# Will this change to a Trainium2 kernel pass its check?

The kernel runs 3 model parts in a row (pythia1b, helium, granmoe) on the 8 cores of one Trainium2 chip. It is written with Tile and Bass and kept as a source tree under src/, which a build step joins into one file. The check builds it, runs it in the instruction-level simulator with the race detector on, and compares the outputs with a reference. The source before the change passes.

## The change

~~~diff
--- a/src/common/rows.py
+++ b/src/common/rows.py
@@ -1,21 +1,21 @@
 from src.common import evacuate, transpose
 from src.common.names import P
 Q = 96
-def turn_one(k, s, own, tensors, *marks):
+def turn_one(k, s, own, tensors, *marks, engine=None):
     bank = k.banks.next(s)
     done = transpose.into(k, bank, [(bank.b[0:Q, P * t:P * (t + 1)], own[:, Q * t:Q * (t + 1)]) for t in range(2)], P, *marks)
     for t, rows in enumerate(tensors):
-        s.frees(evacuate.copy(k, k.nc.vector, bank, done, rows[:, 0], bank.b[0:Q, P * t:P * (t + 1)]), rows)
+        s.frees(evacuate.copy(k, engine or k.nc.vector, bank, done, rows[:, 0], bank.b[0:Q, P * t:P * (t + 1)]), rows)
     s.frees(done, own)
 def send_one(k, tensors):
     k.x.send_home([rows[:] for rows in tensors], lambda r: [(rows[:, r], rows[:, 0]) for rows in tensors])
-def turn(k, s, own, which, rows, out, *marks):
+def turn(k, s, own, which, rows, out, *marks, engine=None):
     nc, n = k.nc, len(which)
     bank = k.banks.next(s)
     pairs = [(bank.b[0:Q, P * (n * t + i):P * (n * t + i + 1)], own[j][:, Q * t:Q * (t + 1)]) for t in range(2) for i, j in enumerate(which)]
     done = transpose.into(k, bank, pairs, P, *marks)
     src = bank.b[0:Q, 0:2 * P * n].rearrange("p (t f) -> p t f", t=2)
-    there = evacuate.copy(k, nc.vector, bank, done, out, src)
+    there = evacuate.copy(k, engine or nc.vector, bank, done, out, src)
     s.frees(done, *(own[j] for j in which))
     s.frees(there, rows)
 def send(k, dst, src):
--- a/src/helium/fold.py
+++ b/src/helium/fold.py
@@ -16,6 +16,14 @@
     s.frees(done, p.recv[j])
     s.frees(there, p.own[j], row)
     return there
+def tile_on_dve(k, s, j):
+    p, nc, acc, row = k.he, k.nc, k.py.acc[0], k.py.own[1][j]
+    first, m = fold.parts_on_dve(k, acc, p.recv[j])
+    m = k.dve.up(nc.vector.tensor_tensor(out=acc[:, 0, :], in0=acc[:, 0, :], in1=acc[:, 1, :], op=ALU.add), after=m)
+    there = k.dve.up(nc.vector.tensor_tensor(out=p.own[j][:], in0=acc[:, 0, :], in1=row[:], op=ALU.add), after=m)
+    s.frees(first, p.recv[j])
+    s.frees(there, p.own[j], row, acc)
+    return there
 def arrived(k, s):
     p = k.he
     s.frees(k.pool.up(k.nc.gpsimd.tensor_copy(out=p.seen[:], in_=p.recv[1][0:1, 0, 0:16])), p.seen, p.recv[1])
--- a/src/schedule.py
+++ b/src/schedule.py
@@ -21,7 +21,7 @@
     with tc.manual_schedule():
         setup.early(k)
         first_loads(k)
-        k.x = Exchange(k, [t[:] for t in targets] + [t[:, :, :, :] for t in (k.py.late_rows, k.he.all_rows)], 17)
+        k.x = Exchange(k, [t[:] for t in targets] + [t[:, :, :, :] for t in (k.py.late_rows, k.he.all_rows)], 18)
         first_rows(k)
         attention_and_late_rows(k)
         late_exchange(k)
@@ -79,7 +79,9 @@
         down.grid(k, s, LATE, EVEN)
     k.x.scatter_parts(p.recv[LATE][0][:], p.part[LATE][0][:])
     with Section(k) as s:
-        down.tiles(k, s, LATE, ODD)
+        wait(k.nc.sync, down.tiles(k, s, LATE, ODD[:1]))
+        k.stream.run(s, granmoe_load.cache(k, "v"), 2)
+        down.tiles(k, s, LATE, ODD[1:])
     k.x.scatter_parts(p.recv[LATE][1][:], p.part[LATE][1][:])
 def late_exchange(k):
     p = k.py
@@ -146,38 +148,41 @@
     scalar = k.nc.scalar
     with Section(k) as s:
         scalar.preload_act_table(ACT.Sqrt)
-        turned = keys.pairs(k, s, range(6))
-        early = fold.tile_on_dve(k, s, EARLY, 0)
+        turned = keys.pairs(k, s, range(4))
         helium_fold.last_rows(k, s)
-        turned += keys.pairs(k, s, range(6, 12))
-        rows.turn_one(k, s, p.own[EARLY][0], p.first_rows, early)
+        turned += keys.pairs(k, s, range(4, 12))
     k.x.send(k.gr.y1[:], he.own24[:], repeat="R p t -> S p R t")
     with Section(k) as s:
         helium_down.tiles(k, s, range(9, 16, 2))
     k.x.scatter_parts(he.recv[1][:], he.part[1][:])
-    rows.send_one(k, p.first_rows)
-    with Section(k) as s:
-        down.tiles(k, s, EARLY, ODD[4:5], scalar)
+    with Section(k) as s:
         h, squared = granmoe_norm.rows(k, s)
-        wait(k.nc.sync, h)
-        k.stream.run(s, granmoe_load.cache(k, "v"))
         root = granmoe_norm.root(k, s, squared)
         there = granmoe_project.emit(k, s, h, root)
-        down.tiles(k, s, EARLY, ODD[5:6], scalar)
+        down.tiles(k, s, EARLY, ODD[4:5], scalar)
         new, marks = granmoe_project.turn(k, s, there)
-        down.tiles(k, s, EARLY, ODD[6:], scalar)
+        early = fold.tile_on_dve(k, s, EARLY, 0)
+        folded = helium_fold.tile_on_dve(k, s, 0)
+        down.tiles(k, s, EARLY, ODD[5:], scalar)
+        rows.turn_one(k, s, p.own[EARLY][0], p.first_rows, early, engine=scalar)
         helium_fold.arrived(k, s)
+    rows.send_one(k, p.first_rows)
     k.x.scatter_parts(p.recv[EARLY][1][:], p.part[EARLY][1][:])
+    with Section(k) as s:
+        there = granmoe_scores.emit(k, s, turned, *marks)
+        rows.turn(k, s, he.own, (0,), he.rows, he.rows[:, :, 0, 0:128], folded, engine=scalar)
+    rows.send(k, he.all_rows[:, :, :, 0:128], he.rows[:, :, :, 0:128])
+    with Section(k) as s:
+        folded = helium_fold.tile(k, s, 1)
+        there = granmoe_mix.turn(k, s, there)
+        wait(k.nc.sync, there)
+        rows.turn(k, s, he.own, (1,), he.rows, he.rows[:, :, 0, 128:256], folded, engine=scalar)
+    rows.send(k, he.all_rows[:, :, :, 128:256], he.rows[:, :, :, 128:256])
     rows.store(k, [ENG.SP], [*rows.both(k.nc.sync, p.rows[LATE], p.late_rows, out[0][192:384, :]),
                             *rows.half(k.nc.sync, [t[:] for t in p.first_rows], out[0][0:192, :], 0)])
     with Section(k) as s:
-        there = granmoe_scores.emit(k, s, turned, *marks)
-        folded = [helium_fold.tile(k, s, j) for j in range(2)]
-        there = granmoe_mix.turn(k, s, there)
-        rows.turn(k, s, he.own, (0, 1), he.rows, he.rows[:, :, 0], *folded)
         there = granmoe_mix.values(k, s, [there, new])
         output.project(k, s, there)
-    rows.send(k, he.all_rows, he.rows)
     output.send(k)
     with Section(k) as s:
         folded = fold.tile(k, s, EARLY, 1)
@@ -186,7 +191,7 @@
 def ends(k):
     p = k.py
     with Section(k) as s:
-        warm.fill(k, s, 50)
+        warm.fill(k, s, 16)
         output.finish(k, s)
     k.nc.scalar.dma_start(out=k.outs[2][:, :], in_=k.gr.rows[:])
     seen(k)
~~~

## Review

The diff adds tile_on_dve to src/helium/fold.py, which borrows k.py.acc[0] and k.py.own[1][j] and calls fold.parts_on_dve. Where in src/ are acc, own, parts_on_dve and tile_on_dve defined and used, so that the shared memory and its other readers and writers can be listed?

~~~text
$ grep -rnE '\bacc\b|parts_on_dve|tile_on_dve|\bown\b' src
src/schedule.py:88:        fold.tile_on_dve(k, s, LATE, 0)
src/schedule.py:91:        fold.tile_on_dve(k, s, LATE, 1)
src/schedule.py:94:        k.x.gather_tiles(p.y[j][:], p.own[LATE][j][:])
src/schedule.py:117:                   10: lambda _: rows.turn(k, s, p.own[LATE], (0, 1), p.rows[LATE], p.rows[LATE][:, :, 0]),
src/schedule.py:150:        early = fold.tile_on_dve(k, s, EARLY, 0)
src/schedule.py:153:        rows.turn_one(k, s, p.own[EARLY][0], p.first_rows, early)
src/schedule.py:177:        rows.turn(k, s, he.own, (0, 1), he.rows, he.rows[:, :, 0], *folded)
src/schedule.py:184:        rows.turn(k, s, p.own[EARLY], (1,), p.rows[EARLY], p.rows[EARLY][:, :, 0], folded)
src/common/rows.py:4:def turn_one(k, s, own, tensors, *marks):
src/common/rows.py:6:    done = transpose.into(k, bank, [(bank.b[0:Q, P * t:P * (t + 1)], own[:, Q * t:Q * (t + 1)]) for t in range(2)], P, *marks)
src/common/rows.py:9:    s.frees(done, own)
src/common/rows.py:12:def turn(k, s, own, which, rows, out, *marks):
src/common/rows.py:15:    pairs = [(bank.b[0:Q, P * (n * t + i):P * (n * t + i + 1)], own[j][:, Q * t:Q * (t + 1)]) for t in range(2) for i, j in enumerate(which)]
src/common/rows.py:19:    s.frees(done, *(own[j] for j in which))
src/common/rows.py:29:def both(queue, own, rows, out):
src/common/rows.py:30:    n = own.shape[-1]
src/common/rows.py:31:    return [(queue, own[:, :, 0], out[:, 0:n]), (queue, rows[:, :, 1:8].rearrange("p t r f -> p t (r f)"), out[:, n:8 * n])]
src/common/fold.py:5:def parts_on_dve(k, acc, recv):
src/common/fold.py:7:    first = k.dve.up(nc.vector.tensor_tensor(out=acc[:], in0=recv[:, 0:4, :], in1=recv[:, 4:8, :], op=ALU.add))
src/common/fold.py:8:    return first, k.dve.up(nc.vector.tensor_tensor(out=acc[:, 0:2, :], in0=acc[:, 0:2, :], in1=acc[:, 2:4, :], op=ALU.add), after=first)
src/pythia1b/plan.py:49:        self.own = [[a("small", 6144 + 768 * (1 - h) + 384 * j, f"own{h}{j}", [P, HALF], BF, (5, 11)) for j in range(2)] for h in range(2)]
src/pythia1b/plan.py:51:        self.acc = [a("early", 29824, "acc0", [P, 4, HALF], F32, (10, 10)), a("early", 56320, "acc1", [P, 4, HALF], F32, (6, 6))]
src/pythia1b/fold.py:5:def tile_on_dve(k, s, half, j):
src/pythia1b/fold.py:7:    recv, out, acc = p.recv[half][j], p.own[half][j], p.acc[half]
src/pythia1b/fold.py:8:    wait(k.nc.vector, k.mark.get("acc"))
src/pythia1b/fold.py:9:    done, m = fold.parts_on_dve(k, acc, recv)
src/pythia1b/fold.py:10:    m = k.dve.up(nc.vector.tensor_tensor(out=acc[:, 0, :], in0=acc[:, 0, :], in1=acc[:, 1, :], op=ALU.add), after=m)
src/pythia1b/fold.py:11:    there = k.dve.up(nc.vector.scalar_tensor_tensor(out=out[:], in0=acc[:, 0, :], scalar=p.bias[:, j:j + 1], in1=p.xct[:, j, columns(half)], op0=ALU.add, op1=ALU.add), after=m)
src/pythia1b/fold.py:12:    k.mark["acc"] = there
src/pythia1b/fold.py:14:    s.frees(there, out, acc, p.bias, p.xct)
src/pythia1b/fold.py:19:    recv, out = p.recv[half][j], p.own[half][j]
src/pythia1b/rotary.py:12:    own = k.pool.up(nc.gpsimd.tensor_tensor(out=p.turn[:, 0, :], in0=t[0:TURNED, 0, :], in1=p.cos[:], op=ALU.mult))
src/pythia1b/rotary.py:15:    wait(nc.gpsimd, own, bank.free)
src/granmoe/mix.py:22:    own = k.use(k.ident)[0:ROWS, 0:ROWS].unsqueeze(2).to_broadcast([ROWS, ROWS, 2])
src/granmoe/mix.py:24:    bank.free = there = k.dve.up(nc.vector.tensor_tensor(out=pair(p.fresh[:]), in0=pair(bank.f[0:ROWS, at:at + N]), in1=own, op=ALU.mult))
src/build.py:24:    """Names that these statements bind in their own scope."""
src/build.py:67:        self.own = bound(n for n in self.tree.body if n not in self.drop)
src/build.py:71:        if name in self.own:
src/build.py:93:            if not local(n.id) and (n.id in self.own or n.id in self.names):
src/build.py:110:        if isinstance(n, (ast.FunctionDef, ast.AsyncFunctionDef, ast.ClassDef)) and not local(n.name) and n.name in self.own:
(54 lines in all)
~~~

The grep placed acc0 at 29824 of arena early in src/pythia1b/plan.py:51, and showed src/pythia1b/fold.py:8 waiting for k.mark acc before parts_on_dve; the new helium tile_on_dve in the diff has no such wait. Following plan.py:51: which other tensors of src/pythia1b/plan.py lie on bytes 29824 onward of early, and what are the last two numbers of each placement there?

~~~text
$ cat -n src/pythia1b/plan.py | sed -n '1,70p'
1	from src.common.names import BF, F32, P
2	from src.pythia1b.config import FF_TILES, HALF, K, Q, ROWS
3	class Plan:
4	    def __init__(self, k):
5	        a = k.arena.place
6	        self.w_k = a("early", 0, "w_k", [P, K, 256], BF, (0, 2))
7	        self.w_q = a("early", 8192, "w_q", [P, K, 256], BF, (0, 2))
8	        self.w_v = a("early", 16384, "w_v", [P, K, 256], BF, (0, 2))
9	        self.x = [a("early", 24576 + 4096 * i, f"x{i}", [P, 2048], BF, (0, 1)) for i in range(3)]
10	        self.xt = a("early", 36864, "xt", [P, K, ROWS], BF, (1, 2))
11	        self.ha = a("early", 49152, "ha", [P, K, ROWS + 2], BF, (1, 2))
12	        self.hm = a("hm", 0, "hm", [P, K, ROWS + 2], BF, (1, 6))
13	        self.w_o = a("mlp", 0, "w_o", [P, 2, 2048], BF, (0, 10))
14	        self.w_up = [a("mlp", 8192 * (1 + i), f"w_up{i}", [P, 4, 1024], BF, (0, 6)) for i in range(4)]
15	        self.w_down = [a("mlp", 8192 * (5 + i), f"w_down{i}", [P, 2, 2048], BF, (0, 10)) for i in range(4)]
16	        self.stats = a("att", 14208, "stats", [P, 2, 4, 6], F32, (1, 2))
17	        self.sums = a("att", 14400, "sums", [P, 2], F32, (1, 2))
18	        self.junk = a("att", 5376, "junk", [P, 2048], BF, (1, 1))
19	        self.mv = a("att", 14496, "mv", [P, 2, 3], F32, (1, 2))
20	        self.var = a("att", 14528, "var", [P, 2, 2], F32, (1, 2))
21	        self.split = a("att", 14560, "split", [P, 2, 2, 3], BF, (1, 2))
22	        self.mean = a("part", 6144, "mean_bc", [P, ROWS], F32, (2, 8))
23	        self.root = a("part", 7680, "root_bc", [P, ROWS], F32, (2, 8))
24	        self.tmp = [a("part", 9216 + 1536 * i, f"tmp{i}", [P, ROWS], F32, (2, 2)) for i in range(2)]
25	        self.pre = [a("part", 9216 + 768 * i, f"pre{i}", [P, HALF], F32, (3, 8)) for i in range(4)]
26	        self.folded = a("const", 1632, "folded", [P, 14, 2], F32, (2, 6))
27	        self.up_bias = a("const", 1760, "up_bias", [P, FF_TILES, 2], F32, (2, 6))
28	        self.soft = a("const", 1536, "soft", [Q, 4, 4], F32, (3, 4))
29	        self.bias = a("const", 1600, "bias_od", [P, 2], F32, (0, 11))
30	        self.xc = a("att", 2304, "xc", [P, 3, 256], BF, (1, 6))
31	        self.angle_rows = a("att", 1536, "angle_rows", [Q, 2, P], BF, (0, 1))
32	        self.angles = a("part", 2048, "angles", [Q, 4, 4, 32], BF, (0, 2))
33	        self.xct = a("att", 0, "xct", [P, 2, ROWS], BF, (0, 11))
34	        self.cos = a("att", 3840, "cos", [64, ROWS], BF, (0, 2))
35	        self.sin = a("att", 4608, "sin", [64, ROWS], BF, (0, 2))
36	        self.k = a("att", 5376, "k", [P, 2, ROWS], BF, (2, 4))
37	        self.q = a("att", 6912, "q", [P, 2, ROWS], BF, (2, 4))
38	        self.v = a("att", 8448, "v", [P, 3, 256], BF, (2, 4))
39	        self.vt = a("part", 0, "vt", [P, 2, ROWS], BF, (2, 4))
40	        self.turn = a("att", 9984, "turn", [64, 2, ROWS], F32, (2, 2))
41	        self.p = [a("att", 9984 + 768 * i, f"p{i}", [Q, ROWS], BF, (3, 4)) for i in range(4)]
42	        self.pt = [a("att", 3840, "pt_early", [P, 2, HALF], BF, (4, 4)), a("att", 13056, "pt_late", [P, 3, HALF], BF, (4, 4))]
43	        self.mix = [a("att", 1536, "mix_early", [P, 2, HALF], BF, (4, 10)), a("att", 4608, "mix_late", [P, 2, HALF], BF, (4, 5))]
44	        self.hid = [[a("hid", 3072 * (1 - h) + 384 * f, f"hid{h}{f}", [P, HALF], BF, (4, 5) if h else (6, 10)) for f in range(FF_TILES)] for h in range(2)]
45	        self.part = [[a("part", at + 3072 * j, f"part{h}{j}", [P, 8, HALF], BF, life) for j in range(2)] for h, (at, life) in enumerate(((6144, (8.5, 11)), (0, (5, 6))))]
46	        self.recv = [None, [a("late", 3072 * j, f"recv1{j}", [P, 8, HALF], BF, (0, 6)) for j in range(2)]]
47	        self.recv[0] = [a(*at, f"recv0{j}", [P, 8, HALF], BF, life) for j, (at, life) in enumerate(((("att", 2304), (7, 11)), (("mlp", 24576), (10, 11))))]
48	        self.y = [a("late", 6144 + 3072 * j, f"y{j}", [P, 8, HALF], BF, (0, 10)) for j in range(2)]
49	        self.own = [[a("small", 6144 + 768 * (1 - h) + 384 * j, f"own{h}{j}", [P, HALF], BF, (5, 11)) for j in range(2)] for h in range(2)]
50	        self.seen = a("const", 1824, "seen", [1, 16], BF, (0, 1))
51	        self.acc = [a("early", 29824, "acc0", [P, 4, HALF], F32, (10, 10)), a("early", 56320, "acc1", [P, 4, HALF], F32, (6, 6))]
52	        self.first_rows = [a(*at, f"first_rows{t}", [Q, 8, P], BF, (10, 11)) for t, at in enumerate((("mlp", 38912), ("small", 384)))]
53	        self.rows = [a("mlp", 20480, "rows01", [Q, 2, 8, P], BF, (10, 11)), a("small", 8448, "rows1", [Q, 2, 1, 256], BF, (6, 11))]
54	        self.late_rows = k.nc.dram_tensor("late_rows", [Q, 2, 8, 256], BF)
~~~

The same grep showed parts_on_dve writing all of acc at src/common/fold.py:7 with no after argument. Following k.dve.up from src/common/fold.py:7-8: where are up, use, wait and the mark table defined?

~~~text
$ grep -rnE 'def (up|use|wait|run|frees|next|send|send_home|scatter_parts|gather_tiles|a|place|cache)\b|k\.mark\b|mark =|^class |"(early|small)"' src
src/schedule.py:16:def run(tc, ins, outs):
src/schedule.py:40:        wait(k.nc.gpsimd, k.mark["x", 2])
src/schedule.py:47:                k.mark[name, i] = mark
src/schedule.py:72:        s.frees(k.mark["scores"], p.q, p.k)
src/schedule.py:135:    wait(k.nc.tensor, k.mark["hid", EARLY, 7])
src/schedule.py:141:        k.mark["weights", 8 + 4 * half] = marks[2 * half:2 * half + 2]
src/common/arena.py:6:    "small": 12064,
src/common/arena.py:8:    "early": 61504,
src/common/arena.py:15:class Arena:
src/common/arena.py:28:    def place(self, region, at, name, shape, dtype, phases):
src/common/banks.py:2:class Bank:
src/common/banks.py:8:class Banks:
src/common/banks.py:11:    def next(self, section):
src/common/stream.py:3:class Stream:
src/common/stream.py:11:        mark = self.lanes[len(self.marks) % LANES].up(queue.dma_start(out=dst, in_=src), by=16)
src/common/stream.py:17:            mark = count.up(queue.dma_start(out=dst, in_=src), by=16)
src/common/stream.py:20:    def run(self, s, loads, depth=LANES):
src/common/order.py:1:class Count:
src/common/order.py:7:    def up(self, inst, after=None, by=1):
src/common/order.py:19:def wait(engine, *marks):
src/common/order.py:25:class Section:
src/common/order.py:37:    def frees(self, mark, *tensors):
src/common/setup.py:5:def place(k):
src/common/rows.py:21:def send(k, dst, src):
src/common/vectors.py:6:class Vectors:
src/common/matmul.py:10:class Grid:
src/common/exchange.py:6:class Exchange:
src/common/exchange.py:14:    def send(self, dst, src, **pattern):
src/common/exchange.py:19:    def scatter_parts(self, dst, src):
src/common/exchange.py:21:    def gather_tiles(self, dst, src):
src/common/exchange.py:23:    def send_home(self, whole, pairs):
src/common/kernel.py:6:class Kernel:
src/common/kernel.py:15:        self.mark = {}
src/common/kernel.py:19:    def use(self, constant):
src/pythia1b/mix.py:12:    done = transpose.into(k, bank, pairs, Q, k.mark["p", 2 * half], k.mark["p", 2 * half + 1])
src/pythia1b/mix.py:21:    k.mark["pt", half] = there
src/pythia1b/mix.py:27:        done = matmul.group(k, bank, bank.f[:, 0:HALF], pairs, k.mark["pt", half], k.mark["values"])
src/pythia1b/mix.py:29:    k.mark["mix", half] = there
src/pythia1b/norm.py:24:    k.mark["xt", i, h] = evacuate.copy(k, reader, bank, done, p.xt[:, 8 * h:8 * h + 8, i * P:(i + 1) * P], bank.b.rearrange("p (c t) -> p c t", c=8))
src/pythia1b/project.py:11:    wait(engine, *(k.mark["xt", i, c // 8] for i in range(3)))
(112 lines in all)
~~~

plan.py:51 gives acc0 phases (10, 10), so its life may end before another early tile begins, and the second search pointed to wait, Count.up and Section.frees in src/common/order.py. Hazards so far: acc0 rewritten without k.mark acc, acc0 bytes shared, dropped row waits, queue order. From that search: what do up without after, wait and frees really order?

~~~text
$ cat -n src/common/order.py | sed -n '1,60p'
1	class Count:
2	    def __init__(self, tc, name):
3	        self.name, self.sem = name, tc.alloc_semaphore(name)
4	        self.n = 0
5	        self.entry = 0
6	        self.seen = {}
7	    def up(self, inst, after=None, by=1):
8	        if after is not None and after[1] > after[0].entry:
9	            inst.wait_op(after[0].sem, after[1] - after[0].entry, "sem-ge")
10	        inst.then_inc(self.sem, by)
11	        self.n += by
12	        return self, self.n
13	def flat(marks):
14	    for mark in marks:
15	        if isinstance(mark, list):
16	            yield from flat(mark)
17	        elif mark is not None:
18	            yield mark
19	def wait(engine, *marks):
20	    for mark in flat(marks):
21	        count, value = mark
22	        if value > count.entry and value > count.seen.get(engine, 0):
23	            engine.wait_ge(count.sem, value - count.entry)
24	            count.seen[engine] = value
25	class Section:
26	    def __init__(self, k):
27	        self.k, self.done, self.last, self.constants = k, {}, {}, {}
28	    def __enter__(self):
29	        for count in self.k.counts:
30	            count.entry = count.n
31	            count.seen = {}
32	        self.guard = self.k.tc.tile_critical(done=self.done)
33	        self.guard.__enter__()
34	        self.banks = {}
35	        self.k.section = self
36	        return self
37	    def frees(self, mark, *tensors):
38	        count, value = mark
39	        assert value > count.entry, "a mark from before this section"
40	        for t in tensors:
41	            before = self.last.get((t.name, count.name))
42	            self.last[t.name, count.name] = (count, max(value, before[1] if before else 0), t)
43	    def __exit__(self, *exc):
44	        if exc[0] is None:
45	            for bank in self.banks.values():
46	                for mark in flat([bank.free]):
47	                    if mark[1] > mark[0].entry:
48	                        self.frees(mark, bank.tensor)
49	            for count, value, t in self.last.values():
50	                self.done.setdefault((count.sem, value - count.entry), []).append(t[:])
51	            for count in self.k.counts:
52	                if count.n > count.entry:
53	                    self.done.setdefault((count.sem, count.n - count.entry), [])
54	            if self.done:
55	                self.done[next(iter(self.done))].extend(t[:] for t in self.constants.values())
56	            self.k.section = None
57	        return self.guard.__exit__(*exc)
~~~

order.py:7-12 shows that up without after adds no wait, and order.py:19-24 that wait is the helper that adds one inside a section. Following the missing wait before parts_on_dve: do the docs say whether two instructions of one engine that touch the same bytes, a read and then an overwrite, count as ordered for the race detector?

~~~text
$ grep -rnE '[Ss]ame engine|same-engine|one engine|program order|WAR|in order\b|write.after.read|pipelin' docs
(library or docs, not printed)
~~~

The docs search pointed to docs/trainium-docs/engines/02-vector-engine.md:313-325: with relaxed ordering and no semaphore between two consecutive vector instructions, the drain does not secure a read after a write, but those lines did not show the case of an overwrite after a read. Following that open case: what do the libraries say the race detector treats as ordered inside one engine?

~~~text
$ grep -rnE '[Rr]ace.?(detect|cond|check)|detect_race|happens.before|relaxed.order|same.engine|in-order (engine|issue)|WAR\b' lib/concourse
(library or docs, not printed)
~~~

The library search pointed to lib/concourse/race_detector.pyi:2, the stub of the detector, and did not itself state the order inside an engine. The acc0 question stays open: does the documentation in that stub say how an engine's own read followed by its own write to the same bytes is judged?

~~~text
$ cat -n lib/concourse/race_detector.pyi | sed -n '1,80p'
(library or docs, not printed)
~~~

The stub adds that accesses of two engines to the same 32-partition quadrant of a PSUM bank need an order, but did not show how one engine's read then overwrite is judged; acc0 stays open. Following the diff's hunks in src/schedule.py: do the two old LATE folds at lines 88 and 91 share a section, making the mark acc wait real?

~~~text
$ cat -n src/schedule.py | sed -n '76,155p'
76	    rotation.emit(k)
77	    granmoe_mix.halves(k)
78	    with Section(k) as s:
79	        down.grid(k, s, LATE, EVEN)
80	    k.x.scatter_parts(p.recv[LATE][0][:], p.part[LATE][0][:])
81	    with Section(k) as s:
82	        down.tiles(k, s, LATE, ODD)
83	    k.x.scatter_parts(p.recv[LATE][1][:], p.part[LATE][1][:])
84	def late_exchange(k):
85	    p = k.py
86	    with Section(k) as s:
87	        first = up.product(k, s, EARLY, 0)
88	        fold.tile_on_dve(k, s, LATE, 0)
89	        up.finish(k, s, EARLY, 0, *first)
90	        up.tiles(k, s, EARLY, (1, 2))
91	        fold.tile_on_dve(k, s, LATE, 1)
92	        up.tiles(k, s, EARLY, (3, 4, 5))
93	    for j in range(2):
94	        k.x.gather_tiles(p.y[j][:], p.own[LATE][j][:])
95	def helium(k):
96	    nc, p = k.nc, k.py
97	    with Section(k) as s:
98	        more = [(k, s, EARLY, f, *up.product(k, s, EARLY, f)) for f in (6, 7)]
99	        done = more[1][-1]
100	        gains = helium_norm.gains(k, s, 0, range(2))
101	        for one in more:
102	            up.finish(*one)
103	        gains += helium_norm.gains(k, s, 0, range(2, 8))
104	        odd_weights(k, s, gains[0], done)
105	        nc.scalar.preload_act_table(ACT.Sqrt)
106	        wait(nc.scalar, done)
107	        totals = [helium_norm.squares(k, s, 0)]
108	        keys.pad(k, s)
109	        k.stream.run(s, granmoe_load.cache(k, "k", 6) + granmoe_load.projections(k), 4)
110	        def odd_rows(_):
111	            gains.extend(helium_norm.gains(k, s, 1))
112	            totals.append(helium_norm.squares(k, s, 1, totals[0]))
113	        between = {5: lambda _: early_tile(k, s, 0),
114	                   6: lambda _: early_tile(k, s, 1),
115	                   7: odd_rows,
116	                   8: lambda _: early_tile(k, s, 2),
117	                   10: lambda _: rows.turn(k, s, p.own[LATE], (0, 1), p.rows[LATE], p.rows[LATE][:, :, 0]),
118	                   11: lambda _: early_tile(k, s, 3),
119	                   12: lambda _: totals.append(helium_norm.root(k, s, totals[1]))}
120	        made = gate.products(k, s, gains, between)
121	        gate.finish(k, s, made, totals[2])
122	    rows.send(k, p.late_rows, p.rows[LATE])
123	    with Section(k) as s:
124	        down.tiles(k, s, EARLY, EVEN[4:], nc.scalar)
125	    k.x.scatter_parts(p.recv[EARLY][0][:], p.part[EARLY][0][:])
126	    with Section(k) as s:
127	        down.tiles(k, s, EARLY, ODD[:4], nc.scalar)
128	        helium_down.grid(k, s)
129	    k.x.scatter_parts(k.he.recv24[:], k.he.part24[:])
130	    with Section(k) as s:
131	        helium_down.tiles(k, s, range(8, 16, 2))
132	        output.zeros(k, s)
133	    k.x.scatter_parts(k.he.recv[0][:], k.he.part[0][:])
134	def early_tile(k, s, j):
135	    wait(k.nc.tensor, k.mark["hid", EARLY, 7])
136	    down.tiles(k, s, EARLY, EVEN[j:j + 1], k.nc.scalar)
137	def odd_weights(k, s, here, up_done):
138	    wait(k.nc.sync, here)
139	    marks = k.stream.run(s, helium_load.gate_up(k, 1))
140	    for half in range(2):
141	        k.mark["weights", 8 + 4 * half] = marks[2 * half:2 * half + 2]
142	    wait(k.nc.sync, up_done)
143	    k.stream.run(s, helium_load.down(k) + granmoe_load.output(k))
144	def granmoe(k):
145	    p, he, out = k.py, k.he, k.outs
146	    scalar = k.nc.scalar
147	    with Section(k) as s:
148	        scalar.preload_act_table(ACT.Sqrt)
149	        turned = keys.pairs(k, s, range(6))
150	        early = fold.tile_on_dve(k, s, EARLY, 0)
151	        helium_fold.last_rows(k, s)
152	        turned += keys.pairs(k, s, range(6, 12))
153	        rows.turn_one(k, s, p.own[EARLY][0], p.first_rows, early)
154	    k.x.send(k.gr.y1[:], he.own24[:], repeat="R p t -> S p R t")
155	    with Section(k) as s:
~~~

schedule.py:86-92 shows both old LATE folds in one section, so the mark acc wait there was live. Two hazards from the diff stay open: the v cache load moved from granmoe's section to a LATE section near line 82, and the early fold moved after granmoe_project.turn. From plan.py:51: which tensors share arena early, and where does cache v lie?

~~~text
$ grep -rnE 'a\("early"|\bcache\b|phases|EARLY_AT|"(v|vc|v_cache|cache_v)"|kv_|\bcaches?\b' src
src/schedule.py:109:        k.stream.run(s, granmoe_load.cache(k, "k", 6) + granmoe_load.projections(k), 4)
src/schedule.py:163:        k.stream.run(s, granmoe_load.cache(k, "v"))
src/common/arena.py:28:    def place(self, region, at, name, shape, dtype, phases):
src/common/arena.py:36:                assert phases[0] > life[1] or life[0] > phases[1], f"{name} {phases} meets {other} {life}"
src/common/arena.py:37:        self.placed.append((name, lo, lo + size, phases))
src/pythia1b/plan.py:6:        self.w_k = a("early", 0, "w_k", [P, K, 256], BF, (0, 2))
src/pythia1b/plan.py:7:        self.w_q = a("early", 8192, "w_q", [P, K, 256], BF, (0, 2))
src/pythia1b/plan.py:8:        self.w_v = a("early", 16384, "w_v", [P, K, 256], BF, (0, 2))
src/pythia1b/plan.py:9:        self.x = [a("early", 24576 + 4096 * i, f"x{i}", [P, 2048], BF, (0, 1)) for i in range(3)]
src/pythia1b/plan.py:10:        self.xt = a("early", 36864, "xt", [P, K, ROWS], BF, (1, 2))
src/pythia1b/plan.py:11:        self.ha = a("early", 49152, "ha", [P, K, ROWS + 2], BF, (1, 2))
src/pythia1b/plan.py:38:        self.v = a("att", 8448, "v", [P, 3, 256], BF, (2, 4))
src/pythia1b/plan.py:51:        self.acc = [a("early", 29824, "acc0", [P, 4, HALF], F32, (10, 10)), a("early", 56320, "acc1", [P, 4, HALF], F32, (6, 6))]
src/granmoe/plan.py:17:        self.kt = a("early", 0, "g_kt", [P, PAIRS, KEYS], BF, (9, 10))
src/granmoe/plan.py:19:        self.sq = a("early", 14720, "g_sq", [P, K, ROWS], BF, (10, 10))
src/granmoe/plan.py:20:        self.h = a("early", 15104, "g_h", [P, K, ROWS], BF, (10, 10))
src/granmoe/plan.py:21:        self.root = a("early", 15488, "g_root", [P, ROWS], F32, (10, 10))
src/granmoe/plan.py:22:        self.qkv = a("early", 15584, "g_qkv", [P, 2, ROWS], BF, (10, 10))
src/granmoe/plan.py:23:        self.qb = a("early", 15680, "g_qb", [P, PAIRS * 52], BF, (10, 10))
src/granmoe/plan.py:24:        self.vn = a("early", 21152, "g_vn", [ROWS, P], BF, (10, 10))
src/granmoe/plan.py:25:        self.p = a("early", 21440, "g_p", [48, KEYS], BF, (10, 10))
src/granmoe/plan.py:26:        self.fresh = a("early", 17728, "g_fresh", [ROWS, 48], BF, (10, 10))
src/granmoe/plan.py:27:        self.pt = a("early", 20672, "g_pt", [P, RUN, 48], BF, (10, 10))
src/granmoe/plan.py:28:        self.mix = a("early", 18016, "g_mix", [P, 2, ROWS], BF, (10, 10))
src/granmoe/plan.py:29:        self.y2 = a("early", 18112, "g_y2", [P, K, ROWS], BF, (11, 11))
src/granmoe/plan.py:30:        self.rows = a("early", 18496, "g_rows", [ROWS, 1024], BF, (11, 11))
src/granmoe/plan.py:31:        self.soft = a("early", 20544, "g_soft", [48, 4], F32, (10, 10))
src/granmoe/plan.py:32:        self.diagonal = a("early", 20576, "g_diagonal", [48, 48], BF, (10, 10))
src/granmoe/load.py:13:def cache(k, which, n=3):
src/helium/plan.py:6:        self.w_gate = [a("early", 28160 * j, f"w_gate{j}", [P, 8, UNITS], BF, (3, 8)) for j in range(2)]
src/helium/plan.py:7:        self.w_up = [a("early", 28160 * j + 14080, f"h_w_up{j}", [P, 8, UNITS], BF, (3, 8)) for j in range(2)]
src/helium/plan.py:10:        self.g = [a("early", 56320 + 768 * i, f"g{i}", [P, ROWS], F32, (8, 8)) for i in range(2)]
src/helium/plan.py:11:        self.u = [a("early", 57856 + 768 * i, f"u{i}", [P, ROWS], F32, (8, 8)) for i in range(2)]
src/helium/plan.py:12:        self.root = a("early", 59392, "root", [P, ROWS], F32, (8, 8))
src/helium/plan.py:23:        self.acc24 = a("early", 23040, "h_acc24", [P, 4, n], F32, (9, 10))
~~~

Above g_p in phase 10 the list showed acc0 and h_acc24 (23040) in early, arena.py:36 asserts that lives sharing bytes do not meet, and the placement of cache v is not among those lines. The decisive point remains the unguarded overwrite of acc0 after the early fold's read. Do the docs name, near semaphore, overwrite or hazard, the rule for consecutive instructions of one engine?

~~~text
$ grep -rnE 'does not make a same-engine|[Ww]rite-after-read|WAR (hazard|race|dep)|\bWAW\b|overwrit(e|es|ing) .*(engine|semaphore|read)|race detector.*(engine|order|read)|RAW/|anti-dep' docs
(library or docs, not printed)
~~~

The search did not show how one engine's overwrite after its own read is judged; it again pointed to docs/trainium-docs/engines/02-vector-engine.md:325, cut off in print, on consecutive vector instructions without a semaphore. Does the rest of that passage and its neighbours limit the danger to a read after a write, or extend it to a shared scratch tile like acc0?

~~~text
$ cat -n docs/trainium-docs/engines/02-vector-engine.md | sed -n '311,332p'
(library or docs, not printed)
~~~

Lines 311-326 said that, under the conditions noted above, the drain does not protect a read after a write, and did not extend or deny that for an overwrite after a read; line 313 pointed to the section at line 331. Does that section let the helium fold's first write reach acc0 while the early fold's last add still reads it? The placement of cache v stays unread.

~~~text
$ cat -n docs/trainium-docs/engines/02-vector-engine.md | sed -n '331,375p'
(library or docs, not printed)
~~~

Section 331-357 was not found to settle acc0: by start quadrants it holds some vector instructions until the earlier ones end, and what it says of a wait added by Tile, except in tile_critical (opened at order.py:32), concerns its hang pairs. Is the unguarded overwrite of acc0 reported as a race? The placement of cache v and the Exchange count of 18 remain unread and open.

## Verdict

1. The change runs pythia's early fold and a new helium tile_on_dve back to back in one Section; both use k.py.acc[0] (plan.py:51).
2. The two old LATE folds share a Section too (schedule.py:86-92). There src/pythia1b/fold.py:8 waits for k.mark acc, set at line 12, before parts_on_dve rewrites acc.
3. The early fold's last add (line 11) reads acc[:, 0, :]. The new helium function then calls parts_on_dve, whose first add (src/common/fold.py:7) writes all of acc and carries no after. Before that write the diff adds no wait on k.mark acc or on early; order.py:7-12 adds none itself. Section opens tile_critical (order.py:32), so Tile likely adds no wait between the two folds inside it.
4. The earlier adds are covered: each after mark, and the wait on m in line 11, precede the new write. The read in line 11 is the uncovered one. The lines read do not state how the detector judges an overwrite after a read on one engine; the deliberate wait in line 8 makes a report likely.
5. Bytes: arena.py:36 asserts that lives sharing bytes do not meet, and acc0 has phase 10, as the granmoe scratch does.
6. Open: the early load of cache v, whose placement was not read, the Exchange count 18, and the scalar evacuations' banks. They weigh less than step 3.
Result: data race on acc0.

Forecast: data race.

## The check

~~~text
tile_stack_pythia1b_helium_granmoe.py: 49 modules, 1663 lines
E   concourse.bass_interp.WorkerRaceCondition: Worker process crashed during simulation: 1 (exit code 1), 2 (exit code 1), 3 (exit code 1), 4 (exit code 1), 5 (exit code 1), 6 (exit code 1), 7 (exit code 1), 8 (exit code 1)
E   Worker 1 raised bass_rust.RaceCondition: Single-core race (core 0)
E   WRITE(timed_kernel/acc0_189) without proper synchronization with prior op READ(timed_kernel/acc0_189) which is DVE instruction #232, but this WRITE is only synchronized with DVE instructions through #231.
E   Prior Instruction I-2777 : DVE TensorScalarPtr wait:S[dve]>=227 out=[dt.bfloat16@timed_kernel/own00_184_set:[[192, 128], [1, 192]]] in=[dt.float32@timed_kernel/acc0_189_set:[[768, 128], [1, 192]], dt.float32@timed_kernel/bias_od_138_set:[[2, 128], [1, 1]], dt.bfloat16@timed_kernel/xct_142_set:[[768, 128], [1, 192]]] op0=AluOpType.add reverse0=False op1=AluOpType.add reverse1=False apply_transpose=False is_tensor_scalar_addr=False is_scalar_tensor_tensor=True is_tensor_tensor_scan=False negate_second_output=False  update:S[dve]++1 layer=timed_kernel
E   Current Instruction I-2778 : DVE TensorTensor wait:S[DMAHOSTGEN0_88]>=48 out=[dt.float32@timed_kernel/acc0_189_set:[[768, 128], [1, 768]]] in=[dt.bfloat16@timed_kernel/h_recv0_224_set:[[1536, 128], [1, 768]], dt.bfloat16@timed_kernel/h_recv0_224_set+768:[[1536, 128], [1, 768]]] op=AluOpType.add  update:S[dve]++1 layer=timed_kernel
E   Prior READ AP: PhysicalAccessPattern(ap=[[768, 128], [1, 192]], offset=0, dtype=dt.float32, dynamic_ap_info=None, memref='timed_kernel/acc0_189', memsetref='timed_kernel/acc0_189_set', shape_register=None, bass_ap=None)
E   Current WRITE AP: PhysicalAccessPattern(ap=[[768, 128], [1, 768]], offset=0, dtype=dt.float32, dynamic_ap_info=None, memref='timed_kernel/acc0_189', memsetref='timed_kernel/acc0_189_set', shape_register=None, bass_ap=None)
E   Shadow view of prior READ:1775
E   Shadow view of current WRITE:1771
E   Prior Instruction Traceback:
E     File "test_sim_stack_pythia1b_helium_granmoe.py", line 1161, in test_tile_stack_pythia1b_helium_granmoe
E       _rtest()
E     File "test_sim_stack_pythia1b_helium_granmoe.py", line 867, in test_tile_stack_pythia1b_helium_granmoe
E       _ret = tile_stack_pythia1b_helium_granmoe_kernel(tc, ins, outs)
E     File "src/main.py:15, in tile_stack_pythia1b_helium_granmoe_kernel
E       schedule__run(tc, ins, outs)
E     File "src/schedule.py:29, in schedule__run
E       schedule__granmoe(k)
E     File "src/schedule.py:164, in schedule__granmoe
E       early = pythia1b_fold__tile_on_dve(k, s, pythia1b_config__EARLY, 0)
E     File "src/pythia1b/fold.py:11, in pythia1b_fold__tile_on_dve
E       there = k.dve.up(nc.vector.scalar_tensor_tensor(out=out[:], in0=acc[:, 0, :], scalar=p.bias[:, j:j + 1], in1=p.xct[:, j, pythia1b_config__columns(half)], op0=common_names__ALU.add, op1=common_names__ALU.add), after=m)
E   Current Instruction Traceback:
E     File "test_sim_stack_pythia1b_helium_granmoe.py", line 1161, in test_tile_stack_pythia1b_helium_granmoe
E       _rtest()
E     File "test_sim_stack_pythia1b_helium_granmoe.py", line 867, in test_tile_stack_pythia1b_helium_granmoe
E       _ret = tile_stack_pythia1b_helium_granmoe_kernel(tc, ins, outs)
E     File "src/main.py:15, in tile_stack_pythia1b_helium_granmoe_kernel
E       schedule__run(tc, ins, outs)
E     File "src/schedule.py:29, in schedule__run
E       schedule__granmoe(k)
E     File "src/schedule.py:165, in schedule__granmoe
E       folded = helium_fold__tile_on_dve(k, s, 0)
E     File "src/helium/fold.py:21, in helium_fold__tile_on_dve
E       first, m = common_fold__parts_on_dve(k, acc, p.recv[j])
E     File "src/common/fold.py:7, in common_fold__parts_on_dve
E       first = k.dve.up(nc.vector.tensor_tensor(out=acc[:], in0=recv[:, 0:4, :], in1=recv[:, 4:8, :], op=common_names__ALU.add))
E   caused by RuntimeError: in instruction I-2778: OpDebugInfo(OpDebugInfoData { op_name: None, tensorizer_id: None, filename: Some("tile_stack_pythia1b_helium_granmoe.py"), lineno: Some(682), bass_funcname: Some("common_fold__parts_on_dve"), kernel_name: Some("test_tile_stack_pythia1b_helium_granmoe:timed_kernel"), 
E   (The other workers' errors are in this exception's `raised`, and on stderr.)
1 failed
~~~

## Finding the cause

The check answered the question: instruction #232 on DVE reads acc0 at src/pythia1b/fold.py:11, and the write from src/helium/fold.py:21 is synchronised only through #231. Following that traceback to src/helium/fold.py: which names does the file import, and where does tile_on_dve take acc before its first add?

~~~text
$ cat -n src/helium/fold.py | sed -n '1,45p'
1	from src.common import evacuate, fold
2	from src.common.names import ALU
3	from src.helium.config import ROWS
4	def last_rows(k, s):
5	    p, nc, acc = k.he, k.nc, k.he.acc24
6	    first, m = fold.parts_on_dve(k, acc, p.recv24)
7	    there = k.dve.up(nc.vector.tensor_tensor(out=p.own24[:], in0=acc[:, 0, :], in1=acc[:, 1, :], op=ALU.add), after=m)
8	    s.frees(first, p.recv24)
9	    s.frees(there, p.own24, acc)
10	def tile(k, s, j):
11	    p = k.he
12	    bank = k.banks.next(s)
13	    done = fold.parts(k, bank, bank.f[:, 0:ROWS], [p.recv[j][:, r, :] for r in range(8)])
14	    row = k.py.own[1][j]
15	    there = evacuate.add_tensor(k, bank, done, p.own[j][:], bank.f[:, 0:ROWS], row[:])
16	    s.frees(done, p.recv[j])
17	    s.frees(there, p.own[j], row)
18	    return there
19	def tile_on_dve(k, s, j):
20	    p, nc, acc, row = k.he, k.nc, k.py.acc[0], k.py.own[1][j]
21	    first, m = fold.parts_on_dve(k, acc, p.recv[j])
22	    m = k.dve.up(nc.vector.tensor_tensor(out=acc[:, 0, :], in0=acc[:, 0, :], in1=acc[:, 1, :], op=ALU.add), after=m)
23	    there = k.dve.up(nc.vector.tensor_tensor(out=p.own[j][:], in0=acc[:, 0, :], in1=row[:], op=ALU.add), after=m)
24	    s.frees(first, p.recv[j])
25	    s.frees(there, p.own[j], row, acc)
26	    return there
27	def arrived(k, s):
28	    p = k.he
29	    s.frees(k.pool.up(k.nc.gpsimd.tensor_copy(out=p.seen[:], in_=p.recv[1][0:1, 0, 0:16])), p.seen, p.recv[1])
~~~

The traceback names src/pythia1b/fold.py:11 as the earlier read of acc0. To see how the mark acc is set and waited for beside it: which lines of that file import wait, wait for k.mark acc and store it?

~~~text
$ cat -n src/pythia1b/fold.py | sed -n '1,28p'
1	from src.common import evacuate, fold
2	from src.common.names import ALU
3	from src.common.order import wait
4	from src.pythia1b.config import HALF, columns
5	def tile_on_dve(k, s, half, j):
6	    nc, p = k.nc, k.py
7	    recv, out, acc = p.recv[half][j], p.own[half][j], p.acc[half]
8	    wait(k.nc.vector, k.mark.get("acc"))
9	    done, m = fold.parts_on_dve(k, acc, recv)
10	    m = k.dve.up(nc.vector.tensor_tensor(out=acc[:, 0, :], in0=acc[:, 0, :], in1=acc[:, 1, :], op=ALU.add), after=m)
11	    there = k.dve.up(nc.vector.scalar_tensor_tensor(out=out[:], in0=acc[:, 0, :], scalar=p.bias[:, j:j + 1], in1=p.xct[:, j, columns(half)], op0=ALU.add, op1=ALU.add), after=m)
12	    k.mark["acc"] = there
13	    s.frees(done, recv)
14	    s.frees(there, out, acc, p.bias, p.xct)
15	    return there
16	def tile(k, s, half, j):
17	    p = k.py
18	    bank = k.banks.next(s)
19	    recv, out = p.recv[half][j], p.own[half][j]
20	    done = fold.parts(k, bank, bank.f[:, 0:HALF], [recv[:, r, :] for r in range(8)])
21	    there = evacuate.add_tensor(k, bank, done, out[:], bank.f[:, 0:HALF], p.xct[:, j, columns(half)], p.bias[:, j:j + 1])
22	    s.frees(done, recv)
23	    s.frees(there, out, p.bias, p.xct)
24	    return there
~~~

src/helium/fold.py:1-3 imports no wait and lines 20-21 go straight to parts_on_dve, while src/pythia1b/fold.py:8 waits on k.mark acc and line 12 stores it. Does the same wait in the helium function remove the race on acc0, and does any other check then fail?

The message names a WRITE of acc0 by I-2778 without synchronisation with the READ by I-2777, DVE instruction #232; the write is synchronised with DVE only through #231. The read is src/pythia1b/fold.py:11, the last add of the early fold, which takes acc[:, 0, :]. The write is the first add in src/common/fold.py:7, reached from src/helium/fold.py:21, and it fills all of acc. The change puts the helium fold directly after the early fold in one Section (src/schedule.py:164-165) and lends it k.py.acc[0] at src/helium/fold.py:20, but without the wait on k.mark acc that src/pythia1b/fold.py:8 makes before such a write. The early add's own wait for S[dve]>=227 does not cover its completion.

~~~diff
--- a/src/helium/fold.py
+++ b/src/helium/fold.py
@@ -1,5 +1,6 @@
 from src.common import evacuate, fold
 from src.common.names import ALU
+from src.common.order import wait
 from src.helium.config import ROWS
 def last_rows(k, s):
     p, nc, acc = k.he, k.nc, k.he.acc24
@@ -18,6 +19,7 @@
     return there
 def tile_on_dve(k, s, j):
     p, nc, acc, row = k.he, k.nc, k.py.acc[0], k.py.own[1][j]
+    wait(nc.vector, k.mark.get("acc"))
     first, m = fold.parts_on_dve(k, acc, p.recv[j])
     m = k.dve.up(nc.vector.tensor_tensor(out=acc[:, 0, :], in0=acc[:, 0, :], in1=acc[:, 1, :], op=ALU.add), after=m)
     there = k.dve.up(nc.vector.tensor_tensor(out=p.own[j][:], in0=acc[:, 0, :], in1=row[:], op=ALU.add), after=m)
~~~

The helium fold's first add now waits on the vector engine for the early fold's last add, so the race on acc0 should go. The kernel likely passes; the early cache v load and the count of 18 in Exchange were not traced and could still show a different fault.

~~~text
tile_stack_pythia1b_helium_granmoe.py: 49 modules, 1665 lines
Relative error of output 0 in the simulator: 3.685e-03
Relative error of output 1 in the simulator: 4.500e-03
Relative error of output 2 in the simulator: 4.597e-03
1 passed
~~~

The fix was run again with one part left out at a time (lines of the changed kernel):
- src/helium/fold.py:3: needed; without it: E   NameError: name 'wait' is not defined
- src/helium/fold.py:21: needed; without it: E   concourse.bass_interp.WorkerRaceCondition: Worker process crashed during simulation: 1 (exit code 1), 2 (exit code 1), 3 (exit code 1), 4 (exit code 1), 5 (exit code 1), 6 (exit code 1), 7 (exit c

## Why

The changed kernel fails with a RaceCondition on acc0. In one Section, src/schedule.py:164-165 runs the pythia fold and then helium's tile_on_dve, both on k.py.acc[0]. The pythia fold's last add (src/pythia1b/fold.py:11), DVE instruction #232, reads acc[:, 0, :]; the first add in src/common/fold.py:7 then overwrites all of acc and was synchronised with DVE only through #231. Adding wait(nc.vector, k.mark.get("acc")) in src/helium/fold.py made the check pass, and leaving that line out brought back a WorkerRaceCondition.

In these runs, two folds on DVE sharing an acc tile in one Section failed where the second overwrote it without a wait on the mark of the first one's last read, and passed where that wait stood, as it does between the LATE folds.

Read before the verdict: src/pythia1b/plan.py:1-70, src/common/order.py:1-60, lib/concourse/race_detector.pyi:1-80, src/schedule.py:76-155, docs/trainium-docs/engines/02-vector-engine.md:311-332, docs/trainium-docs/engines/02-vector-engine.md:331-375.
